# Will this change to a Trainium2 kernel pass its check?

The kernel runs 3 model parts in a row (electra, cnx2, lstm) on the 8 cores of one Trainium2 chip. It is written with Tile and Bass and kept as a source tree under src/, which a build step joins into one file. The check builds it, runs it in the instruction-level simulator with the race detector on, and compares the outputs with a reference. The source before the change passes.

## The change

~~~diff
--- a/src/lstm/config.py
+++ b/src/lstm/config.py
@@ -15,11 +15,11 @@
     "lstm_b_m": (SPLIT,),
     "lstm_w_mup": (None, SPLIT),
     "lstm_b_mup": (SPLIT,),
-    "lstm_w_mdown": (None, SPLIT),
+    "lstm_w_mdown": (SPLIT, None),
     "lstm_b_mdown": (SPLIT,),
 }
 CHUNKS = ((0, 4), (4, 4), (8, 2), (10, 2))
-BANKS = {"prepare": (5, 6), "gates": (0, 1), "proj": (2, 3), "flip": (4,), "up": (5,), "down": (6, 6, 0, 1)}
+BANKS = {"prepare": (5, 6), "gates": (0, 1), "proj": (2, 3), "flip": (4,), "up": (5,), "down": (5, 6), "fold": (4,)}
 def slot(kt):
     j, t = divmod(kt, 3)
     return (2 * j + t, 0) if t < 2 else (2 * j, 1)
--- a/src/lstm/load.py
+++ b/src/lstm/load.py
@@ -26,7 +26,7 @@
     out = by_unit("l_wo", t("l_wo")[:], i["w_o"][:, :])
     up = by_unit("l_up", t("l_up")[:], i["w_mup"][:, :])
     wide = i["w_mdown"][:, :].rearrange("(k p) c -> p k c", p=128)
-    down = [("l_down", t("l_down")[:, k : k + 4], wide[:, k : k + 4]) for k in range(0, 24, 4)]
+    down = [("l_down", t("l_down")[:, m], wide[:, m]) for m in range(3)]
     return {"in": w_in, "small": small, "back": back, "out": out, "up": up, "down": down}
 def clear_pads(env):
     env.nc.gpsimd.memset(env.tile("l_h")[:, WIDE:], 0.0)
--- a/src/lstm/plan.py
+++ b/src/lstm/plan.py
@@ -1,6 +1,6 @@
 from src.common.env import BF16, F32
 from src.common.vectors import rows_plan
-from src.lstm.config import CHUNKS, GATES, HT, KT, MINE, OWN, SEQ, STEPS, WIDE, XK
+from src.lstm.config import CHUNKS, D, GATES, HT, KT, MINE, OWN, SEQ, STEPS, WIDE, XK
 HID = [("lstm_b_mup", 1)]
 PLAN = rows_plan("l_hid", HID, MINE, "c_load", "l_tail")
 PLAN |= {
@@ -13,7 +13,7 @@
     "l_wo": ([128, KT, OWN], BF16, "c_load", "l_tail"),
     "l_bo": ([1, OWN], BF16, "c_load", "l_tail"),
     "l_up": ([128, KT, MINE], BF16, "c_load", "l_tail"),
-    "l_down": ([128, 8 * HT, OWN], BF16, "c_load", "l_tail"),
+    "l_down": ([128, HT, D], BF16, "c_load", "l_tail"),
     "l_bdown": ([1, OWN], BF16, "c_load", "l_tail"),
     "l_g": ([128, OWN], BF16, "c_load", "l_tail"),
     "l_b": ([128, OWN], BF16, "c_load", "l_tail"),
@@ -38,7 +38,8 @@
         f"l_znT_{i}": ([128, 2, n], BF16, "l_recur", "l_tail"),
         f"l_hin_{i}": ([128, KT, n], BF16, "c_fold_1", "l_tail"),
         f"l_hid_{i}": ([128, HT, n], BF16, "l_recur", "l_tail"),
-        f"l_hall_{i}": ([128, 8, HT, n], BF16, "c_fold_1", "l_tail"),
+        f"l_part_{i}": ([n, 8, OWN], BF16, "l_recur", "l_tail"),
+        f"l_got_{i}": ([n, 8, OWN], BF16, "c_fold_1", "l_tail"),
         f"l_y_{i}": ([n, OWN], BF16, "l_recur", "l_tail"),
     }
 PLAN[f"l_rows"] = ([CHUNKS[-1][1] * SEQ, 8, OWN], BF16, "c_fold_1", "l_tail")
--- a/src/lstm/tail.py
+++ b/src/lstm/tail.py
@@ -31,6 +31,15 @@
     with env.pipes["side"].section(f"up_{i}_{m}") as s:
         full = s.fill(ps, accumulate(ps[:], pairs), [w, t("hin")])
         s.run("scalar", relu, [t("hid"), cols], [full], empties=[ps])
+def down(env, i, blocks):
+    nc, t, n, w = env.nc, tiles(env, i), CHUNKS[i][1] * SEQ, env.tile("l_down")
+    with env.pipes["side"].section(f"down_{i}_{blocks[0]}") as s:
+        for c in blocks:
+            ps = env.arena.turn(BANKS["down"], [n, 2, OWN], name="part")
+            pairs = [(t("hid")[:, m, :], w[:, m, c * 2 * OWN : (c + 1) * 2 * OWN]) for m in range(HT)]
+            full = s.fill(ps, accumulate(ps[:].rearrange("p s c -> p (s c)"), pairs), [w, t("hid")])
+            engine, copy = ("vector", nc.vector.tensor_copy) if c % 2 else ("scalar", nc.scalar.copy)
+            s.run(engine, lambda: copy(t("part")[:, 2 * c : 2 * c + 2, :], ps[:]), [t("part")], [full], empties=[ps])
 def tail(env, i, ps):
     nc, t, (first, steps) = env.nc, tiles(env, i), CHUNKS[i]
     n, rows = steps * SEQ, slice(first * SEQ, (first + steps) * SEQ)
@@ -51,15 +60,16 @@
     yield AWAY
     for m in range(HT):
         up(env, i, m)
-        env.exchange.gather(t("hall")[:, :, m, :], t("hid")[:, m, :], "R p n -> S p R n")
-        yield AWAY if m == HT - 1 else None
-    ys = env.arena.bank(BANKS["down"][i], [n, OWN], name="ldown")
+        yield
+    down(env, i, (0, 1))
+    yield
+    down(env, i, (2, 3))
+    env.exchange.scatter(t("got")[:], t("part")[:], "R p S c -> S p R c")
+    yield AWAY
+    ys = env.arena.turn(BANKS["fold"], [n, OWN], name="lfold")
     bias_row(env, ys[:], n, env.tile("l_bdown")[:])
-    for m in range(HT):
-        for r in range(8):
-            nc.tensor.matmul(ys[:], lhsT=t("hall")[:, r, m, :], rhs=env.tile("l_down")[:, HT * r + m, :], start=False, stop=(m, r) == (HT - 1, 7))
-        if m < HT - 1:
-            yield
+    for r in range(8):
+        nc.tensor.matmul(ys[:], lhsT=env.tile("ident")[:n, :n], rhs=t("got")[:, r, :], start=False, stop=r == 7)
     nc.vector.tensor_tensor(t("y")[:], ys[:], t("z")[:], ALU.add)
     if i == len(CHUNKS) - 1:
         env.exchange.gather(env.tile("l_rows")[:], t("y")[:], "R p c -> S p R c")
--- a/src/schedule.py
+++ b/src/schedule.py
@@ -45,8 +45,8 @@
 def open_second_round(env):
     y1 = env.dram["y1"] = env.nc.dram_tensor("y1_rows", [384, 768], BF16)
     y2 = env.dram["y2"] = env.nc.dram_tensor("y2_rows", [384, 1536], BF16)
-    names = ["l_xin_0", "l_xin_1", "l_xin_2", "l_trail", "l_rows", *(f"l_{t}_{i}" for i in range(len(CHUNKS)) for t in ("all_stats", "hin", "hall"))]
-    env.exchange.open(len(PIECES) + 1 + 3 + 2 + STEPS + 1 + 6 * len(CHUNKS), [env.tile(n)[:] for n in names] + [env.dram["y0"][:, :], y1[:, :], y2[:, :]], stream="lstm")
+    names = ["l_xin_0", "l_xin_1", "l_xin_2", "l_trail", "l_rows", *(f"l_{t}_{i}" for i in range(len(CHUNKS)) for t in ("all_stats", "hin", "got"))]
+    env.exchange.open(len(PIECES) + 1 + 3 + 2 + STEPS + 1 + 4 * len(CHUNKS), [env.tile(n)[:] for n in names] + [env.dram["y0"][:, :], y1[:, :], y2[:, :]], stream="lstm")
 def next_round(env):
     env.exchange.close()
     open_second_round(env)
~~~

## Review

The diff rewrites the tail of the lstm stage: the gather of hall is replaced by partial products, a scatter into got, and a fold on bank 4. The first question, from the hunks of src/lstm/tail.py, is how the whole generator orders its banks, exchanges and yields, and which helper functions place the PSUM tiles there.

~~~text
$ cat -n src/lstm/tail.py | sed -n '1,75p'
1	from src.common.env import ACT, ALU
2	from src.common.norms import inverse_root
3	from src.common.pipeline import accumulate
4	from src.common.transposes import flip
5	from src.common.vectors import column
6	from src.common.weave import AWAY
7	from src.lstm.config import BANKS, CHUNKS, EPS, HT, KT, OWN, SEQ, slot
8	from src.lstm.plan import HID
9	def tiles(env, i):
10	    return lambda name: env.tile(f"l_{name}_{i}")
11	def bias_row(env, ps, n, bias):
12	    env.nc.tensor.matmul(ps, lhsT=env.tile("ones")[0:1, :n], rhs=bias, start=True, stop=False)
13	class Projection:
14	    def __init__(self, env):
15	        self.env, self.ps = env, None
16	    def step(self, i):
17	        env, nc = self.env, self.env.nc
18	        first, steps = next(c for c in CHUNKS if c[0] <= i < sum(c))
19	        if i == first:
20	            self.ps = env.arena.turn(BANKS["proj"], [steps * SEQ, OWN], name="proj")
21	        out = self.ps[(i - first) * SEQ : (i - first + 1) * SEQ, :]
22	        bias_row(env, out, SEQ, env.tile("l_bo")[:])
23	        for kt in range(KT):
24	            q, b = slot(kt)
25	            nc.tensor.matmul(out, lhsT=env.tile("l_trail")[:, i + 1, q, b, :], rhs=env.tile("l_wo")[:, kt, :], start=False, stop=kt == KT - 1)
26	def up(env, i, m):
27	    nc, t, n, w, cols = env.nc, tiles(env, i), CHUNKS[i][1] * SEQ, env.tile("l_up"), env.tile("l_hid_cols")
28	    ps = env.arena.turn(BANKS["up"], [128, n], name="lup")
29	    pairs = [(w[:, kt, m * 128 : (m + 1) * 128], t("hin")[:, kt, :]) for kt in range(KT)]
30	    relu = lambda: nc.scalar.activation(t("hid")[:, m, :], ps[:], ACT.Relu, bias=column(env, "l_hid", HID, "lstm_b_mup")[:, m : m + 1])
31	    with env.pipes["side"].section(f"up_{i}_{m}") as s:
32	        full = s.fill(ps, accumulate(ps[:], pairs), [w, t("hin")])
33	        s.run("scalar", relu, [t("hid"), cols], [full], empties=[ps])
34	def tail(env, i, ps):
35	    nc, t, (first, steps) = env.nc, tiles(env, i), CHUNKS[i]
36	    n, rows = steps * SEQ, slice(first * SEQ, (first + steps) * SEQ)
37	    nc.vector.tensor_tensor(t("z")[:], ps[:], t("res")[:], ALU.add)
38	    nc.vector.bn_stats(t("stats")[:], t("z")[:])
39	    env.exchange.gather(t("all_stats")[:], t("stats")[:], "R p c -> S p R c")
40	    yield AWAY
41	    small, zn, znT, out = t("small"), t("zn"), t("znT"), t("hin")
42	    nc.vector.bn_aggr(small[:, 0:2], t("all_stats")[:].rearrange("p r c -> p (r c)"))
43	    inverse_root(env, small[:, 2:3], small[:, 1:2], EPS)
44	    nc.vector.tensor_scalar(zn[:], t("z")[:], small[:, 0:1], small[:, 2:3], op0=ALU.subtract, op1=ALU.mult)
45	    nc.vector.tensor_tensor(zn[:], zn[:], env.tile("l_g")[:n, :], ALU.mult)
46	    nc.vector.tensor_tensor(t("znb")[:], zn[:], env.tile("l_b")[:n, :], ALU.add)
47	    flip(env, znT[:, 0:1, :], [t("znb")[:, 0:128]], BANKS["flip"], nc.vector.tensor_copy)
48	    flip(env, znT[0:64, 1:2, :], [t("znb")[:, 128:192]], BANKS["flip"], nc.vector.tensor_copy)
49	    pairs = [(out[:, 0:8, :], znT[:, 0, :]), (out[:, 8:12, :], znT[0:64, 1, :])]
50	    env.exchange.send(pairs, out[:], repeat="R (b u) n -> S (R u) b n", sizes={"u": 16})
51	    yield AWAY
52	    for m in range(HT):
53	        up(env, i, m)
54	        env.exchange.gather(t("hall")[:, :, m, :], t("hid")[:, m, :], "R p n -> S p R n")
55	        yield AWAY if m == HT - 1 else None
56	    ys = env.arena.bank(BANKS["down"][i], [n, OWN], name="ldown")
57	    bias_row(env, ys[:], n, env.tile("l_bdown")[:])
58	    for m in range(HT):
59	        for r in range(8):
60	            nc.tensor.matmul(ys[:], lhsT=t("hall")[:, r, m, :], rhs=env.tile("l_down")[:, HT * r + m, :], start=False, stop=(m, r) == (HT - 1, 7))
61	        if m < HT - 1:
62	            yield
63	    nc.vector.tensor_tensor(t("y")[:], ys[:], t("z")[:], ALU.add)
64	    if i == len(CHUNKS) - 1:
65	        env.exchange.gather(env.tile("l_rows")[:], t("y")[:], "R p c -> S p R c")
66	        nc.sync.dma_start(out=env.outs[2][rows, :].rearrange("p (r c) -> p r c", r=8), in_=env.tile("l_rows")[:])
67	        return
68	    every = env.dram["y2"]
69	    env.exchange.gather(every[rows, :].rearrange("p (r c) -> p r c", r=8), t("y")[:], "R p c -> S p R c")
70	    yield AWAY
71	    nc.sync.dma_start(out=env.outs[2][rows, :], in_=every[rows, :])
~~~

Line 31 of src/lstm/tail.py opens a "side" section, as the new down does; PSUM handling sits behind env.arena. Lines 54 and 60 show the old order was left to plain gathers and matmuls. Line 3 imports from src/common/pipeline.py: which waits do fill, run and empties set on part, and do they join the reads of ps and hid?

~~~text
$ cat -n src/common/pipeline.py | sed -n '1,70p'
1	from collections import defaultdict
2	from contextlib import contextmanager
3	class Section:
4	    def __init__(self, env, semaphores):
5	        self.env, self.sems, self.counts = env, semaphores, dict.fromkeys(semaphores, 0)
6	        self.touched = defaultdict(dict)
7	        self.emptied, self.waited, self.last = {}, {}, None
8	    def _wait(self, engine, after):
9	        queue = getattr(self.env.nc, engine)
10	        for sem, value in after:
11	            if self.waited.get((engine, id(sem)), 0) < value:
12	                queue.wait_ge(sem, value)
13	                self.waited[engine, id(sem)] = value
14	    def _signal(self, engine, inst):
15	        self.counts[engine] += 1
16	        inst.then_inc(self.sems[engine], 1)
17	        return self.sems[engine], self.counts[engine]
18	    def _touch(self, engine, tiles):
19	        for t in tiles:
20	            self.touched[engine][t.name] = t
21	    def fill(self, ps, matmuls, tiles, signal=True, after=()):
22	        self._wait("tensor", [*after, *self.emptied.pop(ps.name, ())])
23	        for out, lhsT, rhs, start, stop in matmuls:
24	            inst = self.env.nc.tensor.matmul(out, lhsT=lhsT, rhs=rhs, start=start, stop=stop)
25	        self._touch("tensor", [ps, *tiles])
26	        self.last = None if signal else inst
27	        return self._signal("tensor", inst) if signal else None
28	    def run(self, engine, thunk, tiles, after=(), empties=(), signal=True):
29	        self._wait(engine, after)
30	        inst = thunk()
31	        self._touch(engine, [*tiles, *empties])
32	        if not signal:
33	            return None
34	        token = self._signal(engine, inst)
35	        for ps in empties:
36	            self.emptied.setdefault(ps.name, []).append(token)
37	        return token
38	    def done(self):
39	        if self.last is not None:
40	            self._signal("tensor", self.last)
41	        return {(self.sems[e], self.counts[e]): [t[:] for t in tiles.values()] for e, tiles in self.touched.items()}
42	class Pipeline:
43	    def __init__(self, env, name):
44	        self.env, self.name = env, name
45	        self.sems = {engine: env.tc.alloc_semaphore(f"{name}_{engine}") for engine in ("tensor", "scalar", "vector")}
46	    @contextmanager
47	    def section(self, name):
48	        done = {}
49	        with self.env.tc.tile_critical(name=f"{self.name}_{name}", done=done):
50	            section = Section(self.env, self.sems)
51	            yield section
52	            done |= section.done()
53	def accumulate(out, pairs):
54	    return [(out, lhsT, rhs, k == 0, k == len(pairs) - 1) for k, (lhsT, rhs) in enumerate(pairs)]
~~~

Lines 5 to 50 of src/common/pipeline.py show each section counting from zero on shared semaphores, and a fill waiting for the tokens in after and for emptied entries under that PSUM name; hid joins the touched list. Line 38 of the changed src/lstm/tail.py, in down, uses env.arena.turn, so src/common/arena.py is next: how does turn place tiles on banks, and when does a bank return to use?

~~~text
$ cat -n src/common/arena.py | sed -n '1,70p'
1	import concourse.bass as bass
2	from src.common.env import BF16, F32
3	SBUF_BYTES = 207 * 1024
4	BANK_BYTES = 2048
5	BANKS = 8
6	SIZE = {BF16: 2, F32: 4}
7	def width(shape, dtype):
8	    n = SIZE[dtype]
9	    for d in shape[1:]:
10	        n *= d
11	    return -(-n // 32) * 32
12	def lay_out(plan, order):
13	    at = {stage: i for i, stage in enumerate(order)}
14	    placed, offsets = [], {}
15	    for name, (shape, dtype, first, last) in sorted(plan.items(), key=lambda kv: (-width(*kv[1][:2]), kv[0])):
16	        a, b, w = at[first], at[last], width(shape, dtype)
17	        assert a <= b, name
18	        busy = sorted((lo, hi) for lo, hi, c, d in placed if not (d < a or b < c))
19	        spot = 0
20	        for lo, hi in busy:
21	            if spot + w <= lo:
22	                break
23	            spot = max(spot, hi)
24	        offsets[name] = spot
25	        placed.append((spot, spot + w, a, b))
26	        assert spot + w <= SBUF_BYTES, f"{name}: SBUF is full at {spot + w}"
27	    return offsets, max(hi for _, hi, _, _ in placed)
28	class Arena:
29	    def __init__(self, tc, stack, plan, order):
30	        self.plan, self.tiles, self.lasting = plan, {}, {}
31	        self.offsets, self.used = lay_out(plan, order)
32	        self.sbuf = stack.enter_context(tc.tile_pool(name="arena", bufs=1))
33	        self.psum = stack.enter_context(tc.tile_pool(name="banks", bufs=1, space=bass.MemoryType.PSUM))
34	        self.turns = {}
35	    def tile(self, name):
36	        if name not in self.tiles:
37	            shape, dtype, _, _ = self.plan[name]
38	            self.tiles[name] = self.sbuf.tile(list(shape), dtype, name=name, tag=name, offset=self.offsets[name])
39	        return self.tiles[name]
40	    def bank(self, at, shape, dtype=F32, name="bank"):
41	        assert at * BANK_BYTES + width(shape, dtype) <= BANKS * BANK_BYTES
42	        return self.psum.tile(list(shape), dtype, name=f"{name}_{at}", tag=f"{name}_{at}_{self.count()}", offset=at * BANK_BYTES)
43	    def fixed(self, key, at, shape, dtype=F32):
44	        if key not in self.lasting:
45	            self.lasting[key] = self.bank(at, shape, dtype, name=key)
46	        return self.lasting[key]
47	    def count(self):
48	        self.turns["n"] = self.turns.get("n", 0) + 1
49	        return self.turns["n"]
50	    def turn(self, banks, shape, dtype=F32, name="turn"):
51	        k = self.turns[banks] = self.turns.get(banks, -1) + 1
52	        return self.bank(banks[k % len(banks)], shape, dtype, name)
~~~

Lines 50 to 52 of src/common/arena.py rotate a counter keyed by the bank tuple, so down with (5, 6) shares the counter of prepare; line 42 names PSUM tiles by name and bank. Those lines set no wait for bank return. Following BANKS, turn and tail from the diff: who else places tiles on banks 4, 5 and 6, and who runs the tail generators?

~~~text
$ grep -rnE 'BANKS\b|arena\.(turn|bank|fixed)|tail\(|pipes\[|Pipeline\(|\"scatter|\.scatter\(|def scatter|def flip|AWAY\b' src
src/electra/project.py:15:    ps = env.arena.turn(PROJECT["qk"], [128, part.cols], name="qk")
src/electra/project.py:22:    ps = env.arena.bank(PROJECT["v"], [128, KEYS, 64], name="v")
src/electra/rows.py:15:    ps = env.arena.bank(part.banks["out"], [128, K, n], name="out")
src/electra/rows.py:31:    ps = env.arena.turn(part.banks["up"], [128, GROUP, n], name="up")
src/electra/rows.py:35:    with env.pipes[part.pipe].section(f"up_{part.name}_{g}") as s:
src/electra/rows.py:45:    ps, last = env.arena.bank(part.banks["down"], [128, K, n], name="down"), (KH - 1, K - 1)
src/electra/attend.py:7:        ps = env.arena.turn(part.banks["scores"], [128, 2, 512], name="scores")
src/electra/attend.py:14:    row = env.arena.bank(part.banks["row"], [1, part.tiles, 128], name="maxrow")
src/electra/attend.py:22:        ps = env.arena.turn(part.banks["keys"], [128, part.cols], name="keys")
src/electra/attend.py:31:        ps = env.arena.turn(part.banks["mix"], [n, 4, 65], name="mix")
src/electra/attend.py:40:    env.exchange.scatter(env.tile(f"e_got_{part.name}")[:], env.tile(f"e_mix_{part.name}")[:], "R p S e -> S p R e")
src/cnx2/config.py:16:BANKS = {"prepare": (5, 6), "piece": (0, 1, 2), "sums": (3, 4), "up": (0, 1, 2), "total": 3, "down": (0, 1, 2, 3, 4)}
src/cnx2/mlp.py:1:from src.cnx2.config import BANKS, CT, HALO, HIDDEN, HT, OWN, PADDED, PIECES, POS, WIN
src/cnx2/mlp.py:15:    ps = [env.arena.turn(BANKS["up"], [128, 8, OWN], name="up") for _ in range(HT)]
src/cnx2/mlp.py:34:    ps = env.arena.bank(BANKS["total"], [128, 8 * HT], name="total")
src/cnx2/mlp.py:49:        banks = [env.arena.turn(BANKS["down"], [128, n], name="down") for _ in piece]
src/cnx2/mlp.py:50:        with env.pipes["chain"].section(f"down_{b}_{piece[0]}") as s:
src/cnx2/mlp.py:56:        env.exchange.scatter(env.tile(f"c_got_{b}_{p}")[:], send[:], "R p S k c -> S p R k c")
src/cnx2/conv.py:1:from src.cnx2.config import BANKS, EPS, OWN, PIECES, TAPS
src/cnx2/conv.py:5:    return ColumnNorm(env, f"c_n_{b}", BANKS["sums"], chan(env, f"g_a{b}"), EPS)
src/cnx2/conv.py:9:    u = env.arena.turn(BANKS["piece"], [128, len(piece), OWN], name="conv")
src/cnx2/fold.py:1:from src.cnx2.config import BANKS, CT, HALO, OWN, PIECES
src/cnx2/fold.py:8:    ps = env.arena.turn(BANKS["piece"], [128, len(piece), got.shape[3]], name="fold")
src/cnx2/load.py:1:from src.cnx2.config import BANKS, CHANNEL, CT, HALO, HID, POS, TAPS
src/cnx2/load.py:24:    vectors.turn(env, "c_chan", BANKS["prepare"])
src/cnx2/load.py:26:    vectors.turn(env, "c_hid", BANKS["prepare"])
src/cnx2/load.py:36:    vectors.add_through(env, hid(env, f"b_up{b}"), env.tile(f"c_up_{b}"), chan(env, f"b_a{b}", "bf"), BANKS["prepare"])
src/schedule.py:60:    env.pipes = {name: Pipeline(env, name) for name in ("chain", "side")}
src/common/warm.py:5:    nc, ps = env.nc, env.arena.fixed("junk", JUNK_BANK, [128, 512], F32)
src/common/warm.py:9:    ps = env.arena.fixed("junk", JUNK_BANK, [128, 512], F32)
src/common/arena.py:5:BANKS = 8
src/common/arena.py:41:        assert at * BANK_BYTES + width(shape, dtype) <= BANKS * BANK_BYTES
src/common/weave.py:1:DONE, AWAY = object(), object()
src/common/weave.py:23:            if name not in self.stages or self.step(name) in (AWAY, DONE):
src/common/transposes.py:2:def flip(env, out, blocks, banks, copy, rows=None):
src/common/transposes.py:5:    ps = env.arena.turn(banks, [width, len(blocks), n + n % 2], BF16, name="flip")
src/common/vectors.py:32:    ps = env.arena.turn(banks, [128, tiles], name="bias")
src/common/exchange.py:21:    def scatter(self, out, in_, pattern, landing=None, **how):
src/common/norms.py:38:                self.mean = self.env.arena.turn(self.banks, [128, n], name="mean")
src/common/norms.py:47:        v = env.arena.turn(self.banks, [n, 1], name="var")
(61 lines in all)
~~~

The list shows cnx2 rotating over its own banks, prepare on (5, 6), the junk bank of warm.py, and pipes chain and side made at line 60 of src/schedule.py; it was cut at 40 lines, so src/lstm users are unseen. In src/schedule.py, which the diff edits, what order of stages and generators governs the tails, the SBUF lifetimes and exchange?

~~~text
$ cat -n src/schedule.py | sed -n '1,80p'
1	from src.cnx2 import chain as c_chain
2	from src.cnx2 import load as c_load
3	from src.cnx2 import mlp as c_mlp
4	from src.cnx2.config import PIECES, SHARDS as C_SHARDS
5	from src.cnx2.plan import PLAN as C_PLAN, STAGES as C_STAGES
6	from src.common import consts
7	from src.common.arena import Arena
8	from src.common.env import BF16
9	from src.common.exchange import Exchange
10	from src.common.pipeline import Pipeline
11	from src.common.stream import LIMIT, Stream
12	from src.common.warm import warm
13	from src.common.weave import Side
14	from src.electra import chain as e_chain
15	from src.electra import load as e_load
16	from src.electra import project as e_project
17	from src.electra.config import SHARDS as E_SHARDS
18	from src.electra.plan import PLAN as E_PLAN
19	from src.lstm import chain as l_chain
20	from src.lstm import load as l_load
21	from src.lstm import recur as l_recur
22	from src.lstm.config import CHUNKS, SHARDS as L_SHARDS, STEPS
23	from src.lstm.plan import PLAN as L_PLAN, STAGES as L_STAGES
24	SHARDS = E_SHARDS | C_SHARDS | L_SHARDS
25	ORDER = ["start", "c_load", "e_project", "e_attend_a", "e_rows_a", *C_STAGES, *L_STAGES, "end"]
26	PLAN = consts.PLAN | E_PLAN | C_PLAN | L_PLAN
27	LATE = {"e_attend_b": "c_up_0", "e_rows_b": "c_emit", "e_emit_a": "l_recur", "e_emit_b": "l_recur", "c_emit_": "l_recur"}
28	def settle(plan):
29	    early = {"e_attend_b": "e_rows_a", "e_rows_b": "e_rows_a", "e_emit_a": "c_conv_0", "e_emit_b": "c_conv_0", "c_emit": "c_fold_1"}
30	    return {name: (shape, dtype, early.get(first, first), LATE.get(last, last)) for name, (shape, dtype, first, last) in plan.items()}
31	def plan_loads(env):
32	    ll = l_load.loads(env)
33	    small, now = e_load.loads(env)
34	    env.stream.vectors(small + c_load.vector_loads(env))
35	    env.stream.vectors_later = {"e_got_a": ll["small"]}
36	    env.stream.load(now)
37	    rest = c_load.loads(env, 0) + c_load.loads(env, 1) + ll["in"] + ll["back"] + ll["out"] + ll["up"] + ll["down"]
38	    sizes = {"e_got_a": 3.6, "c_edges": 1.2, "c_hall_0_2": 0.6, "c_sizes_0": 0.5, "c_got_0_2": 1.3, "c_hall_1_2": 0.8, "c_sizes_1": 0.5}
39	    env.stream.plan({key: (mb * 1e6, LIMIT) for key, mb in sizes.items()} | {"l_xin_2": (0, 300_000)}, rest)
40	def open_first_round(env):
41	    y0 = env.dram["y0"] = env.nc.dram_tensor("y0_rows", [640, 512], BF16)
42	    names = ["e_got_a", "c_edges", "e_got_b", "c_sizes_0", "c_sizes_1"]
43	    names += [f"c_{t}_{b}_{p}" for t in ("hall", "got") for b in range(2) for p in range(len(PIECES))]
44	    env.exchange.open(3 + 2 * (2 * len(PIECES) + 1) + 2, [env.tile(n)[:] for n in names] + [y0[:, :]])
45	def open_second_round(env):
46	    y1 = env.dram["y1"] = env.nc.dram_tensor("y1_rows", [384, 768], BF16)
47	    y2 = env.dram["y2"] = env.nc.dram_tensor("y2_rows", [384, 1536], BF16)
48	    names = ["l_xin_0", "l_xin_1", "l_xin_2", "l_trail", "l_rows", *(f"l_{t}_{i}" for i in range(len(CHUNKS)) for t in ("all_stats", "hin", "hall"))]
49	    env.exchange.open(len(PIECES) + 1 + 3 + 2 + STEPS + 1 + 6 * len(CHUNKS), [env.tile(n)[:] for n in names] + [env.dram["y0"][:, :], y1[:, :], y2[:, :]], stream="lstm")
50	def next_round(env):
51	    env.exchange.close()
52	    open_second_round(env)
53	    l_recur.share_first(env)
54	def run(env, stack):
55	    nc, tc = env.nc, env.tc
56	    env.arena = Arena(tc, stack, settle(PLAN), ORDER)
57	    print("SBUF bytes per partition:", env.arena.used)
58	    env.exchange, env.stream, env.side = Exchange(env), Stream(env), Side()
59	    env.next_round = lambda: next_round(env)
60	    env.pipes = {name: Pipeline(env, name) for name in ("chain", "side")}
61	    with tc.manual_schedule():
62	        e_load.first(env)
63	        consts.make(env)
64	        warm(env, 11)
65	        env.ranks = {"sync": nc.sync.partition_id(), "vector": nc.vector.partition_id(), "gpsimd": nc.gpsimd.partition_id()}
66	        e_project.set_ones(env)
67	        c_load.edges(env)
68	        c_mlp.clear_edges(env)
69	        l_load.clear_pads(env)
70	        open_first_round(env)
71	        plan_loads(env)
72	        e_chain.run(env)
73	        c_chain.run(env)
74	        env.side.add("lstm prepare", l_load.prepare(env))
75	        l_chain.run(env)
76	        env.exchange.close()
~~~

The grep shows scatter at line 21 of src/common/exchange.py, and the diff of src/lstm/tail.py sends part into got through it. The printed lines did not show the waits of the exchange. In src/common/exchange.py, how does scatter count its transfers, hold its source tile, and guard its landing tile?

~~~text
$ cat -n src/common/exchange.py | sed -n '1,75p'
1	from contextlib import ExitStack
2	from src.common.env import GROUPS
3	class Exchange:
4	    def __init__(self, env):
5	        self.env, self.stack, self.round, self.taken = env, None, None, 0
6	    def open(self, sems, landings, stream=None):
7	        self.stack, self.taken = ExitStack(), 0
8	        self.round = self.stack.enter_context(self.env.tc.collective(replica_groups=GROUPS, shared_outs=landings, sems=sems, stream=stream))
9	    def close(self):
10	        assert self.taken == len(self.round.sems), (self.taken, len(self.round.sems))
11	        self.stack.close()
12	        self.round = None
13	    def send(self, pairs, landing, **pattern):
14	        sem, total = self.round.sems[self.taken], 0
15	        self.taken += 1
16	        for out, in_ in pairs:
17	            total += self.round.remote_dma_broadcast_einops(out, in_, remote_sem=sem, **pattern)
18	        self.round.wait_inc(sem, total, acquire=[landing])
19	    def gather(self, out, in_, pattern, landing=None, **how):
20	        self.send([(out, in_)], out if landing is None else landing, repeat=pattern, **how)
21	    def scatter(self, out, in_, pattern, landing=None, **how):
22	        self.send([(out, in_)], out if landing is None else landing, rearrange=pattern, **how)
~~~

Line 10 of src/common/exchange.py asserts that taken equals the declared sems, so the 4 per chunk of the diff must match; line 18 acquires the landing. Line 39 of src/schedule.py hands the stream a pair of numbers per key, (0, 300_000) for l_xin_2. Line 75 starts src/lstm/chain.py: in what order do tails, recurrence steps and waits reach the engines there?

~~~text
$ cat -n src/lstm/chain.py | sed -n '1,60p'
1	from src.cnx2 import emit
2	from src.common.env import ACT
3	from src.common.warm import warm
4	from src.electra import emit as e_emit
5	from src.electra.config import SECOND
6	from src.lstm import recur, tail
7	from src.lstm.config import CHUNKS, STEPS
8	EMITS = ("electra emit a", "cnx2 emit", "electra emit b")
9	def run(env):
10	    side, projection = env.side, tail.Projection(env)
11	    side.finish("electra b")
12	    env.nc.scalar.preload_act_table(ACT.Sigmoid)
13	    side.finish("lstm prepare")
14	    side.add("cnx2 emit", emit.emit(env))
15	    side.add("electra emit b", e_emit.emit(env, SECOND))
16	    side.add("unpack", emit.unpack(env))
17	    warm(env, 4)
18	    side.go("unpack")
19	    env.stream.advance("l_xin_2")
20	    names = [f"tail {c}" for c in range(len(CHUNKS))]
21	    ps = recur.drive(env, 0)
22	    for i in range(STEPS):
23	        recur.step(env, i, ps)
24	        side.go("unpack", 1)
25	        if i + 1 < STEPS:
26	            ps = recur.drive(env, i + 1)
27	        if i > 0:
28	            projection.step(i - 1)
29	            for c, (first, steps) in enumerate(CHUNKS):
30	                if first + steps == i:
31	                    side.add(names[c], tail.tail(env, c, projection.ps))
32	        side.share(EMITS, 2 if i < 4 else 1)
33	        warm(env, 1 if any(n in side.stages for n in names) else 5)
34	        for name in names:
35	            side.window(name, 3)
36	    warm(env, 6)
37	    projection.step(STEPS - 1)
38	    side.finish(*EMITS)
39	    side.add(names[-1], tail.tail(env, len(CHUNKS) - 1, projection.ps))
40	    side.race()
~~~

Lines 21 to 40 of src/lstm/chain.py interleave recurrence steps, emits and at most three parts of each tail per step, with the last tail raced at line 40. Lines 14 to 18 also bring in emit.emit and emit.unpack while l_recur tiles live. In src/cnx2/emit.py, which tiles, queues and waits does unpack use that share time with the tail?

~~~text
$ cat -n src/cnx2/emit.py | sed -n '1,40p'
1	import concourse.bass as bass
2	from src.cnx2.config import CT, OWN, PIECES
3	from src.common.transposes import flip
4	from src.lstm.config import CHUNKS, OWN as UNITS, SEQ
5	def hand_over(env, p):
6	    at = slice(PIECES[p][0], PIECES[p][-1] + 1)
7	    env.exchange.gather(env.tile(f"l_xin_{p}")[:], env.tile("c_y")[:, at, :], "R p k c -> S p R k c")
8	def unpack(env):
9	    x = env.tile("l_x")[:].rearrange("p k (r c) -> p k r c", c=OWN)
10	    for r in range(8):
11	        for p, piece in enumerate(PIECES):
12	            env.nc.vector.tensor_copy(x[:, piece[0] : piece[-1] + 1, r, :], env.tile(f"l_xin_{p}")[:, r])
13	        yield
14	def emit(env):
15	    nc, y, rows, every = env.nc, env.tile("c_y"), env.tile("c_rows"), env.dram["y1"]
16	    flip(env, rows[:].rearrange("p (k c) -> p k c", c=128), [y[:, k, :] for k in range(CT)], (5, 6), nc.scalar.copy)
17	    yield
18	    spots = every[:, :].rearrange("(r p) c -> r p c", p=OWN)
19	    for lo in range(0, OWN, 16):
20	        env.exchange.gather(spots[:, lo : lo + 16, :], rows[lo : lo + 16, :], "R p c -> S R p c", landing=every[:, :])
21	        yield
22	    nc.sync.dma_start(out=env.outs[1][:, :], in_=every[:, :])
23	    cols = bass.ds(env.ranks["sync"] % 4 * UNITS, UNITS)
24	    for i, (first, steps) in enumerate(CHUNKS):
25	        nc.sync.dma_start(out=env.tile(f"l_res_{i}")[:], in_=every[first * SEQ : (first + steps) * SEQ, cols])
26	    yield
~~~

Line 16 of src/cnx2/emit.py turns on (5, 6) with scalar.copy, another user of the counter that down shares. Open hazards: turn called inside a section by down where up calls it before, part written by two engines, bank 4 for fold beside flip, SBUF fit. How does tile_critical in lib/concourse treat entry waits, tiles made inside, and done?

~~~text
$ grep -rnE 'tile_critical|critical_done|in_critical|_critical\b|inside a critical|critical section' lib/concourse
(library or docs, not printed)
~~~

The grep pointed to lib/concourse/tile_rust.pyi, where tile_critical is declared at line 849, with boundary insertion at line 1127; the printed lines did not yet show its contract. From that pointer: what does tile_critical promise about waits at entry, tiles allocated inside the body, tiles written by several engines, and the done mapping?

~~~text
$ cat -n lib/concourse/tile_rust.pyi | sed -n '845,924p'
(library or docs, not printed)
~~~

Line 854 of lib/concourse/tile_rust.pyi shows done as a map from semaphore and count to access patterns; those lines did not show the contract for tiles made inside a body. The question stays: what do the pages in docs say of entry waits, tiles allocated inside tile_critical, and done with one tile under several semaphores?

~~~text
$ grep -rnE 'tile_critical|done=|critical (section|body)|inside (a|the) (critical|body)' docs
(library or docs, not printed)
~~~

The grep pointed to docs/trainium-docs/programming-models/02-tile.md, lines 118 to 160: Tile puts no waits between the instructions of one body, and a tile under several keys of done finishes when all are reached, which answers the done question. Still open: which waits cover banks of tiles made inside the body, as in down?

~~~text
$ cat -n docs/trainium-docs/programming-models/02-tile.md | sed -n '116,172p'
(library or docs, not printed)
~~~

Lines 141 to 157 of docs/trainium-docs/programming-models/02-tile.md say that with done= Tile holds an instruction of the body behind prior work on whichever tensors that instruction accesses, and that the listed values count from entry; they did not settle tiles made inside the body, which stays open. Also open are SBUF fit, the load stream, bf16 rounding and whether config defines D. What does the check report for the changed kernel?

## Verdict

1. The change splits w_mdown by rows, computes partial sums in two side sections, scatters part into got, and folds on bank 4. 2. Semaphore count: per tail the old code sent stats, hin, three hall gathers and y, or rows (src/lstm/tail.py:39, 50, 54, 65, 69, HT = 3 by the load hunk), six; now stats, hin, scatter and y or rows, four, matching the new open and src/common/exchange.py:10. 3. Banks 5 and 6: arena.py:50-52 alternates, so the two blocks of one section get different banks and names whatever parity src/cnx2/emit.py:16 leaves. pipeline.py:18-20 therefore keeps both tiles in done. Copies wait on the fill token (line 29). 4. hid, part and got: the docs page, lines 141-157, gives the instructions of a body with done= waits on earlier work on their tensors and finishes part only when the scalar and vector keys are both reached; exchange.py:18 acquires got before the fold. 5. Queue order: chain.py:34-35 opens at most three parts of a tail, and AWAY follows the scatter; likely no cycle. 6. Open: a PSUM tile made inside the body, bank 4 users beyond the listing, SBUF fit of part, the size limit of the load stream, D in config, and bf16 partial rounding. The heaviest is the tile inside the body; Tile likely orders its bank as for any tile, so the kernel likely passes.

Forecast: passes.

## The check

~~~text
tile_stack_electra_cnx2_lstm.py: 37 modules, 1366 lines
Relative error of output 0 in the simulator: 2.749e-03
Relative error of output 1 in the simulator: 4.247e-03
Relative error of output 2 in the simulator: 5.205e-03
1 passed
~~~

## What the pass rests on

The check passed with output 2 at 5.205e-03, so the open points on the bank handover came out well. The candidate is empties=[ps] in down, which alone puts the copies' engine on the bank in done. Following side.window from src/lstm/chain.py line 35 into src/common/weave.py: can down(0, 1) and down(2, 3) be traced back to back?

~~~text
$ cat -n src/common/weave.py | sed -n '1,50p'
1	DONE, AWAY = object(), object()
2	def run_all(stage):
3	    for _ in stage:
4	        pass
5	class Side:
6	    def __init__(self):
7	        self.stages = {}
8	    def add(self, name, stage):
9	        assert name not in self.stages, name
10	        self.stages[name] = stage
11	    def step(self, name):
12	        got = next(self.stages[name], DONE)
13	        if got is DONE:
14	            del self.stages[name]
15	        return got
16	    def go(self, name, quanta=1):
17	        for _ in range(quanta):
18	            if name not in self.stages:
19	                return
20	            self.step(name)
21	    def window(self, name, quanta):
22	        for _ in range(quanta):
23	            if name not in self.stages or self.step(name) in (AWAY, DONE):
24	                return
25	    def finish(self, *names):
26	        for name in names:
27	            while name in self.stages:
28	                self.step(name)
29	    def share(self, names, quanta):
30	        for name in names:
31	            while quanta and name in self.stages:
32	                self.step(name)
33	                quanta -= 1
34	    def race(self, quanta=3):
35	        while self.stages:
36	            for name in reversed([*self.stages]):
37	                self.window(name, quanta)
~~~

The lines of src/common/weave.py, 21 to 24, let one window run three parts until AWAY, and the tail yields after each of three up calls, so the next window traces down(0, 1) and down(2, 3) in one go with no recurrence step between. With the bank handover taken away from the copies, what does the check report for the second section's fills?

The argument empties=[ps] of the copies in down makes line 31 of src/common/pipeline.py touch the PSUM tile under scalar or vector, so done lists it there as well as under tensor. Banks 5 and 6 then return only when both the matmuls and the copy are over. Without it, done calls the tile finished at the tensor count alone, and the matmuls of down(2, 3) may overwrite a bank that a copy of down(0, 1) still reads. The failure should be a data race between tensor and scalar or vector.

~~~diff
--- a/src/lstm/tail.py
+++ b/src/lstm/tail.py
@@ -39,7 +39,7 @@
             pairs = [(t("hid")[:, m, :], w[:, m, c * 2 * OWN : (c + 1) * 2 * OWN]) for m in range(HT)]
             full = s.fill(ps, accumulate(ps[:].rearrange("p s c -> p (s c)"), pairs), [w, t("hid")])
             engine, copy = ("vector", nc.vector.tensor_copy) if c % 2 else ("scalar", nc.scalar.copy)
-            s.run(engine, lambda: copy(t("part")[:, 2 * c : 2 * c + 2, :], ps[:]), [t("part")], [full], empties=[ps])
+            s.run(engine, lambda: copy(t("part")[:, 2 * c : 2 * c + 2, :], ps[:]), [t("part")], [full])
 def tail(env, i, ps):
     nc, t, (first, steps) = env.nc, tiles(env, i), CHUNKS[i]
     n, rows = steps * SEQ, slice(first * SEQ, (first + steps) * SEQ)
~~~

Data race: the build likely accepts the kernel, and the race detector then reports RaceCondition on PSUM bank 5 or 6 between a matmul of down(2, 3) and a copy of down(0, 1).

~~~text
tile_stack_electra_cnx2_lstm.py: 37 modules, 1366 lines
E   concourse.bass_interp.WorkerRaceCondition: Worker process crashed during simulation: 1 (exit code 1), 2 (exit code 1), 3 (exit code 1), 4 (exit code 1), 5 (exit code 1), 6 (exit code 1), 7 (exit code 1), 8 (exit code 1)
E   Worker 1 raised bass_rust.PsumBankConflict: PSUM bank conflict (core 0): PE WRITE(part_6_3066) and the earlier Activation READ(part_6_3048) both use PSUM bank 6, partitions 0-31, and nothing orders them: the earlier instruction is Activation instruction #110 and engine PE is only synchronized with Activation instructions through #105. Two engines may not access one 2048-byte PSUM bank within the same 32-partition quadrant at the same time, reads included and whether or not their bytes overlap (here partitions 0-127 on Activation and 0-127 on PE): the bank is one single-ported RAM per partition and the hardware does not arbitrate. On trn2 the NEFF runs to completion and NRT reports TRAINIUM_NC_ERROR_TYPE_PSUM_COLLISION (NRT_EXEC_COMPLETED_WITH_ERR, code 1004), a colliding read can return corrupted data and a colliding Activation or DVE write is mostly dropped; measured for every pairing of a PE write, an Activation read or write and a DVE read or write in one block, clean across quadrants and across banks. Order the two with a semaphore wait, or put them on different banks. (neuro
E   Prior Instruction I-3054 : ACT TensorCopy wait:S[side_scalar]>=7 out=[dt.bfloat16@l_part_0_3052_set:[[1536, 128], [1, 384]]] in=[dt.float32@part_6_3048_set:[[384, 128], [1, 384]]]  update:S[side_scalar]++1 layer=timed_kernel
E   Current Instruction I-3067 :  PE Matmult wait:S[side_tensor]>=9 out=[dt.float32@part_6_3066_set:[[384, 128], [1, 384]]] in=[dt.bfloat16@l_down_204_set+768:[[4608, 128], [1, 384]], dt.bfloat16@l_hid_0_2900_set:[[384, 128], [1, 128]]] start_tensor_calc=True stop_tensor_calc=False tile_size=(128, 128) tile_position=(0, 0)  layer=timed_kernel
E   Prior READ AP: PhysicalAccessPattern(ap=[[384, 128], [1, 384]], offset=0, dtype=dt.float32, dynamic_ap_info=None, memref='part_6_3048', memsetref='part_6_3048_set', shape_register=None, bass_ap=None)
E   Current WRITE AP: PhysicalAccessPattern(ap=[[384, 128], [1, 384]], offset=0, dtype=dt.float32, dynamic_ap_info=None, memref='part_6_3066', memsetref='part_6_3066_set', shape_register=None, bass_ap=None)
E   Prior Instruction Traceback:
E     File "test_sim_stack_electra_cnx2_lstm.py", line 1161, in test_tile_stack_electra_cnx2_lstm
E       _rtest()
E     File "test_sim_stack_electra_cnx2_lstm.py", line 867, in test_tile_stack_electra_cnx2_lstm
E       _ret = tile_stack_electra_cnx2_lstm_kernel(tc, ins, outs)
E     File "src/main.py:8, in tile_stack_electra_cnx2_lstm_kernel
E       schedule__run(common_env__Env(tc=tc, nc=tc.nc, ins=ins, outs=outs), stack)
E     File "src/schedule.py:75, in schedule__run
E       lstm_chain__run(env)
E     File "src/lstm/chain.py:35, in lstm_chain__run
E       side.window(name, 3)
E     File "src/common/weave.py:23, in window
E       if name not in self.stages or self.step(name) in (common_weave__AWAY, common_weave__DONE):
E     File "src/common/weave.py:12, in step
E       got = next(self.stages[name], common_weave__DONE)
E     File "src/lstm/tail.py:64, in lstm_tail__tail
E       lstm_tail__down(env, i, (0, 1))
E     File "src/lstm/tail.py:42, in lstm_tail__down
E       s.run(engine, lambda: copy(t("part")[:, 2 * c : 2 * c + 2, :], ps[:]), [t("part")], [full])
E     File "src/common/pipeline.py:30, in run
E       inst = thunk()
E     File "src/lstm/tail.py:42, in <lambda>
E       s.run(engine, lambda: copy(t("part")[:, 2 * c : 2 * c + 2, :], ps[:]), [t("part")], [full])
E   Current Instruction Traceback:
E     File "test_sim_stack_electra_cnx2_lstm.py", line 1161, in test_tile_stack_electra_cnx2_lstm
E       _rtest()
E     File "test_sim_stack_electra_cnx2_lstm.py", line 867, in test_tile_stack_electra_cnx2_lstm
E       _ret = tile_stack_electra_cnx2_lstm_kernel(tc, ins, outs)
E     File "src/main.py:8, in tile_stack_electra_cnx2_lstm_kernel
E       schedule__run(common_env__Env(tc=tc, nc=tc.nc, ins=ins, outs=outs), stack)
E     File "src/schedule.py:75, in schedule__run
E       lstm_chain__run(env)
E     File "src/lstm/chain.py:35, in lstm_chain__run
E       side.window(name, 3)
...
E       full = s.fill(ps, common_pipeline__accumulate(ps[:].rearrange("p s c -> p (s c)"), pairs), [w, t("hid")])
E     File "src/common/pipeline.py:24, in fill
E       inst = self.env.nc.tensor.matmul(out, lhsT=lhsT, rhs=rhs, start=start, stop=stop)
E   (The other workers' errors are in this exception's `raised`, and on stderr.)
1 failed
~~~

## Why

In down of src/lstm/tail.py, fill lists each PSUM tile in done under side_tensor, and empties=[ps] makes run in src/common/pipeline.py list it under the copying engine's semaphore too. 02-tile.md counts a tile under several keys of done= as finished once all are reached. Without the argument, worker 1 raised PsumBankConflict: nothing ordered a matmul of down(2, 3) into bank 6 after the Activation copy of down(0, 1) into l_part_0. The matmul waited on side_tensor; PE was synchronized with Activation only through #105, and the copy was #110. The runs do not isolate the vector copies, the scatter or the fold.

In these runs the kernel passed with down's PSUM tiles listed under their copying engines, as up's was before the change, and failed once down lost that listing.

Read before the verdict: src/lstm/tail.py:1-75, src/common/pipeline.py:1-70, src/common/arena.py:1-70, src/schedule.py:1-80, src/common/exchange.py:1-75, src/lstm/chain.py:1-60, src/cnx2/emit.py:1-40, lib/concourse/tile_rust.pyi:845-924, docs/trainium-docs/programming-models/02-tile.md:116-172.
